# Will this change to a Trainium2 kernel pass its check?

The kernel runs 3 model parts in a row (switch, bloom560, glmedge) on the 8 cores of one Trainium2 chip. It is written with Tile and Bass and kept as a source tree under src/, which a build step joins into one file. The check builds it, runs it in the instruction-level simulator with the race detector on, and compares the outputs with a reference. The source before the change passes.

## The change

~~~diff
--- a/src/bloom560/outproj.py
+++ b/src/bloom560/outproj.py
@@ -21,7 +21,7 @@
     return ticks
 def norm(k, ticks):
     nc, a, pe, v, s, dve, act = k.nc, k.a, k.pe, k.nc.vector, k.nc.scalar, k.dve, k.act
-    warm(k, 3, 12)
+    warm(k, 3, 8)
     for i, (lo, hi) in enumerate(HALVES):
         pe.wait(v, ticks[i])
         last = v.bn_stats(out=a.st2[:, i, :], in_=a.ps[:, lo:hi])
@@ -37,16 +37,16 @@
     dve.wait(nc.tensor, first)
     act.wait(nc.tensor, second)
     ready = {}
-    for odd, bank, eng in ((0, 2, v), (1, 7, s)):
-        zt = a.bank(bank, dtype=BF)
-        for t in range(odd, KT, 2):
-            last = nc.tensor.transpose(zt[:, 64 * (t - odd) : 64 * (t - odd) + 128], a.z3[:, t::KT], a.ident[:])
+    for tiles, bank, eng in (((1, 4, 7), 7, s), ((0, 2, 3, 5, 6), 2, v)):
+        zt = a.bank(bank, dtype=BF).rearrange("p (i t) -> p i t", t=128)
+        for i, t in enumerate(tiles):
+            last = nc.tensor.transpose(zt[:, i, :], a.z3[:, t::KT], a.ident[:])
         pe.wait(eng, pe(last))
-        for t in range(odd, KT, 2):
-            tile, out, g, b = zt[:, 64 * (t - odd) : 64 * (t - odd) + 128], a.h3t[:, t, :], a.gm2f[:, t : t + 1], a.bm2f[:, t : t + 1]
-            if odd:
-                ready[t] = act, act(s.activation(out, tile, ACTF.Identity, bias=b, scale=g))
+        for i, t in enumerate(tiles):
+            out, g, b = a.h3t[:, t, :], a.gm2f[:, t : t + 1], a.bm2f[:, t : t + 1]
+            if eng is s:
+                ready[t] = act, act(s.activation(out, zt[:, i, :], ACTF.Identity, bias=b, scale=g))
             else:
-                ready[t] = dve, dve(v.tensor_scalar(out, tile, g, b, op0=ALU.mult, op1=ALU.add))
+                ready[t] = dve, dve(v.tensor_scalar(out, zt[:, i, :], g, b, op0=ALU.mult, op1=ALU.add))
     return ready
 
--- a/src/bloom560/sections.py
+++ b/src/bloom560/sections.py
@@ -54,7 +54,7 @@
         outproj.begin(k)
         warm(k, 2, 7)
         ticks = outproj.project(k)
-        k.pe.wait(nc.sync, ticks[1])
+        k.pe.wait(nc.sync, ticks[-1])
         loaded = glm_load.load_gate_up(k) | {"g": gain}
         ready = outproj.norm(k, ticks)
         glm_front.own_rows(k)
--- a/src/common/kernel.py
+++ b/src/common/kernel.py
@@ -13,8 +13,9 @@
         self.act, self.dve = Counter(tc, "act", nc.scalar), Counter(tc, "dve", nc.vector)
         self.pid = nc.vector.partition_id()
         self.half = self.pid % 2
+        self.half_t = nc.tensor.partition_id() % 2
     def find_half(self):
-        self.half_t, self.half_s = self.nc.tensor.partition_id() % 2, self.nc.scalar.partition_id() % 2
+        self.half_s = self.nc.scalar.partition_id() % 2
     def find_index(self):
         self.pid_sp = self.nc.sync.partition_id()
         self.half_sp = self.pid_sp % 2
--- a/src/common/warm.py
+++ b/src/common/warm.py
@@ -3,13 +3,14 @@
     out = k.a.bank(bank) if isinstance(bank, int) else bank
     for _ in range(n):
         k.nc.tensor.matmul(out, k.a.zeros[:, 0:128], k.a.zeros[:], start=True, stop=True)
-def touch(k, pe="", act="", dve="", bank=7):
+def touch(k, pe="", act="", dve="", bank=7, spare=6):
     nc, column = k.nc, k.a.first_column
     for name in pe.split():
         nc.tensor.matmul(k.a.bank(bank)[0:1, 0:1], column(name), k.a.zeros[:, 0:1], start=True, stop=True)
-    for names, eng, c in ((act, nc.scalar, k.act), (dve, nc.vector, k.dve)):
-        for name in names.split():
-            last = eng.activation(column(name), k.a.zeros[:, 0:1], ACTF.Copy) if eng is nc.scalar else eng.memset(column(name), 0.0)
-        if names:
-            c.wait(eng, c(last))
+    for names, eng, c, row in ((act, nc.scalar, k.act, 0), (dve, nc.vector, k.dve, 32)):
+        cells = [column(name) for name in names.split()] + [k.a.bank(spare)[row : row + 1, 0:1]]
+        for cell in cells:
+            rows = slice(0, 128) if cell.shape[0] == 128 else slice(row, row + 1)
+            last = eng.activation(cell, k.a.zeros[rows, 0:1], ACTF.Copy) if eng is nc.scalar else eng.memset(cell, 0.0)
+        c.wait(eng, c(last))
 
--- a/src/glmedge/sections.py
+++ b/src/glmedge/sections.py
@@ -9,7 +9,7 @@
         dve="ps gate3 hid3 part3",
     ):
         k.nc.scalar.preload_act_table_set("silu_and_others")
-        touch(k, pe="w3g own3 y1b", act="x4 gate3 part3")
+        touch(k, pe="w3g own3 y1b", act="x4 gate3 part3", spare=4)
         mlp.residual(k)
         warm(k, 3, 11)
         turned = mlp.turn(k)
@@ -18,7 +18,7 @@
         mlp.down(k, mlp.gate_up(k, turned))
 def finish(k):
     with section(k, "glm_sum", pe="ps same16 parts3 zeros", act="ps zeros y2b", dve="ps y2b"):
-        touch(k, pe="same16", act="y2b")
+        touch(k, pe="same16", act="y2b", spare=4)
         warm(k, 3, 12)
         k.pe.wait(k.nc.sync, mlp.add_up(k))
 
--- a/src/switch/sections.py
+++ b/src/switch/sections.py
@@ -16,10 +16,10 @@
         pool=constants.ALL + " gx2 bx2 wext2 v1 mix1",
     ):
         nc.scalar.preload_act_table_set(LN_EXP)
+        k.find_half()
         first = constants.begin(k)
         k.pool.wait(nc.tensor, first)
-        warm(k, 3, 14)
-        k.find_half()
+        warm(k, 3, 10)
         got_x = front.load_x(k, 0)
         got_c = columns.direct(k, a.ga1, "switch_g_a", 6)
         got_w = qkv.load_w(k, (qkv.K,))
@@ -106,7 +106,7 @@
         outproj.begin(k)
         rest(k, "mix1")
         bloom_load.load_up(k, (0, 1))
-        touch(k, pe="wo1", act="sent", dve="h1", bank=6)
+        touch(k, pe="wo1", act="sent", dve="h1", bank=6, spare=5)
         ticks = outproj.project(k)
         outproj.select(k, ticks)
         finished(k, k.act, "sent")
~~~

## Review

The diff gives touch in src/common/warm.py a spare bank, default 6, which it now writes from the scalar and vector engines. Which sections call touch or warm, and with which bank numbers, across src?

~~~text
$ grep -rnE 'touch\(|warm\(k|a\.bank\(|def bank|with section\(|find_half|half_t' src
src/bloom560/sections.py:12:    with section(
src/bloom560/sections.py:18:        touch(k, pe="comb", act="z2t", dve="y0b z2")
src/bloom560/sections.py:24:    with section(
src/bloom560/sections.py:32:        touch(k, pe="wqkv2", act="qa2 vt2 v2 p2", dve="k2 qb2 s2 mix2")
src/bloom560/sections.py:34:        warm(k, 3, 9)
src/bloom560/sections.py:44:    with section(
src/bloom560/sections.py:51:        touch(k, pe="wo2 wu2_0 wu2_3 wu2_6 wu2_2 wu2_7 wd2_0 wd2_1", act="hid2", dve="z3 h3t")
src/bloom560/sections.py:55:        warm(k, 2, 7)
src/bloom560/sections.py:69:        warm(k, 3, 10)
src/bloom560/mlp.py:9:        bank = a.bank(3 + g % 4)
src/bloom560/front.py:7:    warm(k, 4, 9)
src/bloom560/front.py:19:        zt = a.bank(2 + i, dtype=BF)[:, 0:384]
src/bloom560/outproj.py:24:    warm(k, 3, 12)
src/bloom560/outproj.py:41:        zt = a.bank(bank, dtype=BF)
src/bloom560/prepare.py:45:    pe.wait(v, pe(columns.turn(k, a.bank(7))))
src/bloom560/prepare.py:46:    warm(k, 3, 4)
src/bloom560/prepare.py:47:    cols = dve(v.tensor_copy(a.cols[:], a.bank(7).bitcast(BF)[:, 0 : columns.NT]))
src/bloom560/prepare.py:50:        out = a.bank(7)[:, m : m + 1]
src/bloom560/prepare.py:58:    dve.wait(v, dve(v.tensor_tensor(a.bias2[:, 0:3], a.bank(7)[:, 0:3], a.cols[:, at : at + 3], op=ALU.add)))
src/bloom560/qkv.py:13:        cols, bank, head_a, head_b = slice(512 * c, 512 * c + 512), a.bank(self.banks[m]), slice(0, 64), slice(64, 128)
src/bloom560/qkv.py:36:        vt = a.bank(self.banks[TURNED], dtype=BF)[:, 0:512]
src/switch/experts.py:8:        outs = {t: a.bank(bank)[:, 256 * (t % 2) : 256 * (t % 2) + SLOTS] for t in tiles}
src/switch/experts.py:25:        out, cols = a.bank((5, 6, 4, 7)[m % 4]), slice(128 * m, 128 * m + 128)
src/switch/experts.py:42:        first, second = a.bank(low)[:, 0 : hi - lo], a.bank(high)[:, 0 : hi - lo]
src/switch/experts.py:63:            out = a.bank(banks[h])[:, (hi - lo) * h * (lo > 0) : (hi - lo) * (h * (lo > 0) + 1)]
src/switch/experts.py:71:            k.act(nc.scalar.copy(a.back[:, :, lo:hi], a.bank(3).rearrange("p (h f) -> p h f", h=2)))
src/switch/fallback.py:9:    turned = a.bank(2, dtype=BF)[:, 0:768]
src/switch/fallback.py:20:        cols, out = slice(128 * m, 128 * m + 128), a.bank(3)
src/switch/sections.py:11:    with section(
src/switch/sections.py:21:        warm(k, 3, 14)
src/switch/sections.py:22:        k.find_half()
src/switch/sections.py:92:        warm(k, 0, 4)
src/switch/sections.py:95:    with section(
src/switch/sections.py:109:        touch(k, pe="wo1", act="sent", dve="h1", bank=6)
src/switch/sections.py:117:    with section(
src/switch/sections.py:124:        touch(k, pe="compact", act="hc relu1", dve="hid1")
src/switch/sections.py:125:        warm(k, 5, 2)
src/switch/sections.py:132:        warm(k, 5, 3)
src/switch/route.py:12:    nc, a, v, dve, ps = k.nc, k.a, k.nc.vector, k.dve, k.a.bank(7)
src/switch/route.py:16:    warm(k, 6, 9)
(82 lines in all)
~~~

Calls of touch stand in three section files, but 42 of 82 lines were not shown. Which bank uses, touch calls and half_t reads are in src/glmedge, whose two touches get spare=4 in the diff?

~~~text
$ grep -rnE 'touch\(|warm\(k|bank|section\(|half_t|a\.ps|ps\[|def ' src/glmedge
src/glmedge/sections.py:4:def feed(k):
src/glmedge/sections.py:5:    with section(
src/glmedge/sections.py:12:        touch(k, pe="w3g own3 y1b", act="x4 gate3 part3")
src/glmedge/sections.py:14:        warm(k, 3, 11)
src/glmedge/sections.py:17:        warm(k, 3, 3)
src/glmedge/sections.py:19:def finish(k):
src/glmedge/sections.py:20:    with section(k, "glm_sum", pe="ps same16 parts3 zeros", act="ps zeros y2b", dve="ps y2b"):
src/glmedge/sections.py:21:        touch(k, pe="same16", act="y2b")
src/glmedge/sections.py:22:        warm(k, 3, 12)
src/glmedge/mlp.py:5:def fold(k, loaded, name, tiles):
src/glmedge/mlp.py:20:def turn(k):
src/glmedge/mlp.py:23:    for half, bank in enumerate((5, 6)):
src/glmedge/mlp.py:24:        out = a.bank(bank, dtype=BF)[:, 0:512]
src/glmedge/mlp.py:30:def gate_up(k, turned):
src/glmedge/mlp.py:37:                out = a.bank(3 + 2 * i + first // 4)[:, 128 * (m % 4) : 128 * (m % 4) + 128]
src/glmedge/mlp.py:45:                gate = act(s.activation(a.gate3[:, lo:hi], a.bank(3 + first // 4)[:, 0 : hi - lo], ACTF.Silu))
src/glmedge/mlp.py:48:                ticks.append(dve(v.tensor_tensor(hid[:, lo:hi], a.gate3[:, lo:hi], a.bank(5 + first // 4)[:, 0 : hi - lo], op=ALU.mult)))
src/glmedge/mlp.py:50:def residual(k):
src/glmedge/mlp.py:53:        k.nc.tensor.matmul(a.bank(BANKS[n]), a.own3[0:32, :], a.y1b[0:32, 512 * (n % 2) : 512 * (n % 2) + 512], start=True, stop=False)
src/glmedge/mlp.py:54:def down(k, hid):
src/glmedge/mlp.py:59:            last = nc.tensor.matmul(a.bank(BANKS[n]), a.hid3[:, m, :], a.wd3[:, m, 512 * n : 512 * n + 512], start=False, stop=m == FT - 1)
src/glmedge/mlp.py:62:        c(copy(a.part3[:, 512 * n : 512 * n + 512], a.bank(BANKS[n])))
src/glmedge/mlp.py:63:def add_up(k):
src/glmedge/mlp.py:66:        cols, out = slice(512 * n, 512 * n + 512), a.bank(BANKS[n])[0:16, :]
src/glmedge/front.py:7:def constants(k):
src/glmedge/front.py:11:def own_rows(k):
src/glmedge/front.py:13:def round_rows(k, done):
src/glmedge/front.py:17:    one = dve(v.tensor_copy(a.y1b[:, lo:mid], a.ps[:, lo:mid]))
src/glmedge/front.py:22:    two = act(s.copy(a.y1b[:, mid:hi], a.ps[:, mid:hi]))
src/glmedge/front.py:30:def scale(k, two, rstd):
src/glmedge/load.py:1:def load_gain(k):
src/glmedge/load.py:4:def load_gate_up(k):
src/glmedge/load.py:10:def load_down(k):
~~~

The list shows gate_up writing PSUM banks 3 + 2*i + first//4, which reaches bank 4, and turn using banks 5 and 6. In src/glmedge/mlp.py, which wait orders the tensor engine's bank 4 writes after the scalar and vector writes that touch with spare=4 adds?

~~~text
$ cat -n src/glmedge/mlp.py | sed -n '1,75p'
1	from src.common.arena import BF
2	from src.common.kernel import ACTF, ALU
3	from src.glmedge.config import FT, KT
4	BANKS = (0, 1, 2, 7)
5	def fold(k, loaded, name, tiles):
6	    a, v, dve = k.a, k.nc.vector, k.dve
7	    if "g" in loaded:
8	        for ticket in loaded.pop("g"):
9	            v.wait_ge(*ticket)
10	        dve.wait(v, dve(v.tensor_copy(a.g3f[:], a.g3[:])))
11	    for ticket in loaded.pop(name, ()):
12	        v.wait_ge(*ticket)
13	    w = a.w3g if name == "gate" else a.w3u
14	    for t in tiles:
15	        last = v.tensor_scalar_mul(w[:, 0, t, :], w[:, 0, t, :], a.g3f[:, 0, t : t + 1])
16	    dve.wait(v, dve(last))
17	    for t in tiles:
18	        last = v.scalar_tensor_tensor(w[:, 0, t, :], w[:, 1, t, :], a.g3f[:, 1, t : t + 1], w[:, 0, t, :], op0=ALU.mult, op1=ALU.add)
19	    dve(last)
20	def turn(k):
21	    nc, a, act = k.nc, k.a, k.act
22	    ticks = []
23	    for half, bank in enumerate((5, 6)):
24	        out = a.bank(bank, dtype=BF)[:, 0:512]
25	        for t in range(4):
26	            last = nc.tensor.transpose(out[:, 128 * t : 128 * t + 128], a.x4n[:, 4 * half + t :: KT], a.ident[:])
27	        k.pe.wait(nc.scalar, k.pe(last))
28	        ticks.append(act(nc.scalar.copy(a.x4[:, 4 * half : 4 * half + 4, :], out.rearrange("p (k r) -> p k r", k=4))))
29	    return ticks
30	def gate_up(k, turned):
31	    nc, a, pe, v, s, dve, act = k.nc, k.a, k.pe, k.nc.vector, k.nc.scalar, k.dve, k.act
32	    hid = a.hid3[:].rearrange("p m t -> p (m t)")
33	    ticks = []
34	    for i, w in enumerate((a.w3g, a.w3u)):
35	        for first, n in ((0, 4), (4, 2)):
36	            for m in range(first, first + n):
37	                out = a.bank(3 + 2 * i + first // 4)[:, 128 * (m % 4) : 128 * (m % 4) + 128]
38	                for t in range(KT):
39	                    act.wait(nc.tensor, turned[i or t // 4])
40	                    last = nc.tensor.matmul(out, w[:, 0, t, 128 * m : 128 * m + 128], a.x4[:, t, :], start=t == 0, stop=t == KT - 1)
41	            tick = pe(last)
42	            pe.wait(v if i else s, tick)
43	            lo, hi = 128 * first, 128 * (first + n)
44	            if i == 0:
45	                gate = act(s.activation(a.gate3[:, lo:hi], a.bank(3 + first // 4)[:, 0 : hi - lo], ACTF.Silu))
46	            else:
47	                act.wait(v, gate)
48	                ticks.append(dve(v.tensor_tensor(hid[:, lo:hi], a.gate3[:, lo:hi], a.bank(5 + first // 4)[:, 0 : hi - lo], op=ALU.mult)))
49	    return ticks
50	def residual(k):
51	    a = k.a
52	    for n in range(4):
53	        k.nc.tensor.matmul(a.bank(BANKS[n]), a.own3[0:32, :], a.y1b[0:32, 512 * (n % 2) : 512 * (n % 2) + 512], start=True, stop=False)
54	def down(k, hid):
55	    nc, a, pe = k.nc, k.a, k.pe
56	    for n in range(4):
57	        for m in range(FT):
58	            k.dve.wait(nc.tensor, hid[m // 4])
59	            last = nc.tensor.matmul(a.bank(BANKS[n]), a.hid3[:, m, :], a.wd3[:, m, 512 * n : 512 * n + 512], start=False, stop=m == FT - 1)
60	        eng, c, copy = (nc.vector, k.dve, nc.vector.tensor_copy) if n % 2 else (nc.scalar, k.act, nc.scalar.copy)
61	        pe.wait(eng, pe(last))
62	        c(copy(a.part3[:, 512 * n : 512 * n + 512], a.bank(BANKS[n])))
63	def add_up(k):
64	    nc, a, pe = k.nc, k.a, k.pe
65	    for n in range(4):
66	        cols, out = slice(512 * n, 512 * n + 512), a.bank(BANKS[n])[0:16, :]
67	        tick = pe(nc.tensor.matmul(out, a.same16[:], a.parts3[:, cols], start=True, stop=True))
68	        eng, c, copy = (nc.vector, k.dve, nc.vector.tensor_copy) if n % 2 else (nc.scalar, k.act, nc.scalar.copy)
69	        pe.wait(eng, tick)
70	        c(copy(a.y2b[0:16, cols], out))
71	    return tick
~~~

In src/glmedge/mlp.py lines 37-40 the bank 4 matmuls wait on the act counter, turned, which lies behind the scalar touch; those lines show no wait for the vector memset. In src/glmedge/sections.py, does any line between touch and gate_up tie the tensor or scalar engine to the vector engine?

~~~text
$ cat -n src/glmedge/sections.py | sed -n '1,30p'
1	from src.common.order import section
2	from src.common.warm import touch, warm
3	from src.glmedge import mlp
4	def feed(k):
5	    with section(
6	        k, "glm_mlp",
7	        pe="ps w3g w3u x4n x4 own3 y1b hid3 wd3 zeros ident",
8	        act="ps zeros gate3 part3 x4",
9	        dve="ps gate3 hid3 part3",
10	    ):
11	        k.nc.scalar.preload_act_table_set("silu_and_others")
12	        touch(k, pe="w3g own3 y1b", act="x4 gate3 part3")
13	        mlp.residual(k)
14	        warm(k, 3, 11)
15	        turned = mlp.turn(k)
16	        k.pe.wait(k.nc.sync, k.pe.n)
17	        warm(k, 3, 3)
18	        mlp.down(k, mlp.gate_up(k, turned))
19	def finish(k):
20	    with section(k, "glm_sum", pe="ps same16 parts3 zeros", act="ps zeros y2b", dve="ps y2b"):
21	        touch(k, pe="same16", act="y2b")
22	        warm(k, 3, 12)
23	        k.pe.wait(k.nc.sync, mlp.add_up(k))
~~~

In touch, the diff's memset cell is waited on by c.wait(eng, c(last)) alone, and the glm feed section starts in src/glmedge/sections.py line 5. Which lines across src define section, Counter, the bank placement and the first_column helper?

~~~text
$ grep -rnE 'def (section|bank|first_column|wait|__call__|__init__|rest|finished)|class |x4n|glm_feed|glm_edge\.|feed\(k|def own_rows|"ps"' src
src/bloom560/sections.py:21:        finished(k, k.dve, "z2t", "ps")
src/bloom560/sections.py:42:def feed(k):
src/bloom560/attention.py:3:class Attention(Units):
src/bloom560/attention.py:7:    def __init__(self, k, projections):
src/bloom560/attention.py:12:    def wait_for(self, c, *what):
src/bloom560/qkv.py:5:class Projection:
src/bloom560/qkv.py:6:    def __init__(self, k, c, banks):
src/switch/front.py:12:class Tokens:
src/switch/front.py:13:    def __init__(self, k, got):
src/switch/front.py:15:    def wait(self, engine, *key):
src/switch/attention.py:4:class Attention(Units):
src/switch/attention.py:7:    def __init__(self, k, tokens, ones, ready):
src/switch/attention.py:52:class Shifted:
src/switch/attention.py:53:    def __init__(self, tile, at):
src/schedule.py:26:        bloom.feed(k)
src/schedule.py:27:        exchange(k, [(a.x4n[:], a.z4[1:32:2, :])], repeat="R j f -> S (R j) f")
src/schedule.py:29:        glm.feed(k)
src/common/arena.py:14:class Arena:
src/common/arena.py:15:    def __init__(self, tc, *plans):
src/common/arena.py:25:        self.ps = nc.alloc_psum_tensor("ps", [128, 4096], F32)
src/common/arena.py:26:    def first_column(self, name):
src/common/arena.py:31:    def bank(self, b, n=1, dtype=F32):
src/common/stream.py:2:class Stream:
src/common/stream.py:3:    def __init__(self, tc):
src/common/stream.py:22:def rest(k, name):
src/common/order.py:2:class Counter:
src/common/order.py:3:    def __init__(self, tc, name, engine):
src/common/order.py:6:    def __call__(self, ins, by=1):
src/common/order.py:10:    def wait(self, engine, tick):
src/common/order.py:16:def finished(k, counter, *names):
src/common/order.py:19:def section(k, name, **uses):
src/common/exchange.py:29:class Rows:
src/common/exchange.py:30:    def __init__(self, k, tile, every, out):
src/common/softmax.py:13:class Units:
src/common/softmax.py:16:    def __init__(self, k):
src/common/softmax.py:18:    def wait(self, engine, *key):
src/common/kernel.py:7:class Kernel:
src/common/kernel.py:8:    def __init__(self, tc, ins, outs, arena):
src/build.py:43:class Module:
src/build.py:44:    def __init__(self, name):
(46 lines in all)
~~~

src/glmedge/sections.py lines 11-18 hold no vector wait for the tensor engine between touch and gate_up; a tie through x4n and section entry remains open. What do section and Counter in src/common/order.py order, between sections and between engines inside one?

~~~text
$ cat -n src/common/order.py | sed -n '1,50p'
1	from contextlib import contextmanager
2	class Counter:
3	    def __init__(self, tc, name, engine):
4	        self.sem, self.engine, self.n = tc.alloc_semaphore(name), engine, 0
5	        self.seen = {}
6	    def __call__(self, ins, by=1):
7	        ins.then_inc(self.sem, by)
8	        self.n += by
9	        return self.n
10	    def wait(self, engine, tick):
11	        if tick > self.seen.get(engine, 0):
12	            engine.wait_ge(self.sem, tick)
13	            self.seen[engine] = tick
14	    def reset(self):
15	        self.n, self.seen = 0, {}
16	def finished(k, counter, *names):
17	    k.early.setdefault((counter.sem, counter.n), []).extend(getattr(k.a, x)[:] for x in names)
18	@contextmanager
19	def section(k, name, **uses):
20	    counters = dict(pe=k.pe, act=k.act, dve=k.dve, pool=k.pool)
21	    for c in counters.values():
22	        c.reset()
23	    k.stream.reset()
24	    k.early, done = {}, {}
25	    with k.tc.tile_critical(name=name, done=done):
26	        yield
27	        for which, names in uses.items():
28	            c = counters[which]
29	            assert c.n, (name, which)
30	            done.setdefault((c.sem, c.n), []).extend(getattr(k.a, x)[:] for x in names.split())
31	        for key, tensors in (*k.early.items(), *k.stream.done.items()):
32	            done.setdefault(key, []).extend(tensors)
~~~

src/common/order.py lines 19-32 reset the counters and the stream and record finish counts around tile_critical, with no wait between engines inside a section. So the vector memset of bank 4 appears unordered with the gate matmuls; by what rule does the race detector judge two such accesses?

~~~text
$ grep -rnE '[Rr]ace detect|happens.before|vector clock|data race|race condition|detect_race|race_detect' docs
(library or docs, not printed)
~~~

docs/trainium-docs/memories/02-psum.md lines 189 and 206 came up, saying that unordered accesses by two engines to one bank and 32-partition quadrant are reported whatever the bytes. What exceptions or ordering conditions do the surrounding lines give, deciding rows 0 and 32 of the diff's touch?

~~~text
$ cat -n docs/trainium-docs/memories/02-psum.md | sed -n '176,222p'
(library or docs, not printed)
~~~

By line 206 of that page the simulator's race detector raises PsumBankConflict when two engines' accesses to one bank and 32-partition quadrant are unordered. The hazards are glm bank 4 row 32, bank 6 under default spare, bank 5 in switch, the sync wait on ticks[-1] and the regrouped transposes. In src/bloom560/sections.py, what follows each touch with default spare 6?

~~~text
$ cat -n src/bloom560/sections.py | sed -n '10,75p'
10	from src.switch import combine
11	def begin(k):
12	    with section(
13	        k, "bloom_norm",
14	        pe="ps comb back_in ident z2 zeros",
15	        act="ps zeros y0b mv2 z2t",
16	        dve="y0b st2 mv2 z2 qa2 qb2 v2",
17	    ):
18	        touch(k, pe="comb", act="z2t", dve="y0b z2")
19	        k.act.wait(k.nc.scalar, k.act(k.nc.scalar.activation(k.a.y0b[:, 767:768], k.a.zeros[:, 0:1], ACTF.Copy)))
20	        front.norm(k, *combine.combine(k))
21	        finished(k, k.dve, "z2t", "ps")
22	        prepare.pad(k)
23	def attend(k):
24	    with section(
25	        k, "bloom_attention",
26	        pe="ps ident vrows wraw2 ba2 wext2 bx2 wqkv2 zall2_0 zall2_1 vt2 qa2 qb2 k2 p2 pt2 v2 nat2 zeros",
27	        act="ps zeros bias2 qa2 vt2 v2 s2 negm2 p2 pt2 mix2",
28	        dve="ps cols bias2 qb2 k2 alibi2 negm2 s2 pt2 rec2 nat2 mix2",
29	        pool="strip3",
30	    ):
31	        glm_front.constants(k)
32	        touch(k, pe="wqkv2", act="qa2 vt2 v2 p2", dve="k2 qb2 s2 mix2")
33	        biases = prepare.biases(k)
34	        warm(k, 3, 9)
35	        rest(k, "z2t")
36	        load.load_up(k, (6,))
37	        k.dve.wait(k.nc.sync, biases)
38	        load.load_up(k, (2, 7))
39	        load.load_row_biases(k)
40	        load.load_down(k, range(4))
41	        attention.attention(k, biases)
42	def feed(k):
43	    nc = k.nc
44	    with section(
45	        k, "bloom_mlp",
46	        pe="ps zeros ones brow2 ident y0b got2 wo2 z3 h3t hid2 y1b " + " ".join(f"wd2_{i}" for i in range(8)),
47	        act="ps zeros mv2 shift2 z3 h3t gm2f bm2f hid2 cols r3",
48	        dve="g3 g3f w3u",
49	    ):
50	        gain = glm_load.load_gain(k)
51	        touch(k, pe="wo2 wu2_0 wu2_3 wu2_6 wu2_2 wu2_7 wd2_0 wd2_1", act="hid2", dve="z3 h3t")
52	        rest(k, "mix2")
53	        late = load.load_down(k, range(4, 8))
54	        outproj.begin(k)
55	        warm(k, 2, 7)
56	        ticks = outproj.project(k)
57	        k.pe.wait(nc.sync, ticks[1])
58	        loaded = glm_load.load_gate_up(k) | {"g": gain}
59	        ready = outproj.norm(k, ticks)
60	        glm_front.own_rows(k)
61	        finished(k, k.dve, "own3")
62	        gelu = mlp.up(k, ready)
63	        finished(k, k.pe, *(f"wu2_{i}" for i in range(8)))
64	        k.pe.wait(nc.sync, k.pe.n)
65	        glm_load.load_down(k)
66	        nc.scalar.preload_act_table_set(LN_EXP)
67	        glm_mlp.fold(k, loaded, "gate", range(8))
68	        done = mlp.down(k, gelu, late)
69	        warm(k, 3, 10)
70	        glm_front.scale(k, *glm_front.round_rows(k, done))
71	        finished(k, k.dve, *"ps st2 mv2 shift2 z3 h3t gm2f bm2f junk3 r3 strip3 w3g z4".split())
72	        glm_mlp.fold(k, loaded, "up", range(8))
~~~

In src/bloom560/sections.py, warm bank 3 follows the touch at line 32 and warm bank 2 that at line 51. In src/bloom560/outproj.py, which ticks does project return, and do the regrouped transposes keep their waits and banks?

~~~text
$ cat -n src/bloom560/outproj.py | sed -n '1,55p'
1	from src.bloom560.config import EPS, KT
2	from src.common.arena import BF
3	from src.common.kernel import ACTF, ALU
4	from src.common.warm import warm
5	HALVES = ((0, 512), (512, 1024))
6	def row_bias(k, i, lo, start=False):
7	    return k.nc.tensor.matmul(k.a.ps[:, lo : lo + 512], k.a.ones[0:1, :], k.a.brow2[0:1, i, lo : lo + 512], start=start, stop=False, skip_group_check=True)
8	def begin(k):
9	    nc, a = k.nc, k.a
10	    for lo, _ in HALVES:
11	        row_bias(k, 0, lo, start=True)
12	    for lo, hi, at in ((0, 512, 0), (512, 768, 512), (768, 1024, 0)):
13	        nc.tensor.matmul(a.ps[:, lo:hi], a.ident[:], a.y0b[:, at : at + hi - lo], start=False, stop=False, skip_group_check=True)
14	def project(k):
15	    nc, a = k.nc, k.a
16	    ticks = []
17	    for lo, hi in HALVES:
18	        for r in range(8):
19	            last = nc.tensor.matmul(a.ps[:, lo:hi], a.got2[:, r, :], a.wo2[:, r, lo:hi], start=False, stop=r == 7, skip_group_check=True)
20	        ticks.append(k.pe(last))
21	    return ticks
22	def norm(k, ticks):
23	    nc, a, pe, v, s, dve, act = k.nc, k.a, k.pe, k.nc.vector, k.nc.scalar, k.dve, k.act
24	    warm(k, 3, 12)
25	    for i, (lo, hi) in enumerate(HALVES):
26	        pe.wait(v, ticks[i])
27	        last = v.bn_stats(out=a.st2[:, i, :], in_=a.ps[:, lo:hi])
28	    dve.wait(v, dve(last))
29	    dve.wait(s, dve(v.bn_aggr(out=a.mv2[:], in_=a.st2[:, 0:2, :])))
30	    act.wait(s, act(s.activation(a.mv2[:, 1:2], a.mv2[:, 1:2], ACTF.Ln, bias=EPS)))
31	    rstd = act(s.activation(a.mv2[:, 1:2], a.mv2[:, 1:2], ACTF.Exp, scale=-0.5))
32	    act.wait(v, rstd)
33	    shift = dve(v.scalar_tensor_tensor(a.shift2[:], a.mv2[:, 0:1], -1.0, a.mv2[:, 1:2], op0=ALU.mult, op1=ALU.mult))
34	    first = dve(v.tensor_scalar(a.z3[:, 0:512], a.ps[:, 0:512], a.mv2[:, 0:1], a.mv2[:, 1:2], op0=ALU.subtract, op1=ALU.mult))
35	    dve.wait(s, shift)
36	    second = act(s.activation(a.z3[:, 512:1024], a.ps[:, 512:1024], ACTF.Identity, bias=a.shift2[:], scale=a.mv2[:, 1:2]))
37	    dve.wait(nc.tensor, first)
38	    act.wait(nc.tensor, second)
39	    ready = {}
40	    for odd, bank, eng in ((0, 2, v), (1, 7, s)):
41	        zt = a.bank(bank, dtype=BF)
42	        for t in range(odd, KT, 2):
43	            last = nc.tensor.transpose(zt[:, 64 * (t - odd) : 64 * (t - odd) + 128], a.z3[:, t::KT], a.ident[:])
44	        pe.wait(eng, pe(last))
45	        for t in range(odd, KT, 2):
46	            tile, out, g, b = zt[:, 64 * (t - odd) : 64 * (t - odd) + 128], a.h3t[:, t, :], a.gm2f[:, t : t + 1], a.bm2f[:, t : t + 1]
47	            if odd:
48	                ready[t] = act, act(s.activation(out, tile, ACTF.Identity, bias=b, scale=g))
49	            else:
50	                ready[t] = dve, dve(v.tensor_scalar(out, tile, g, b, op0=ALU.mult, op1=ALU.add))
51	    return ready
~~~

project returns two ticks, so ticks[-1] is ticks[1]; lines 37-38 make the tensor engine wait for vector and scalar before the transposes into banks 2 and 7, and before later matmuls. In src/switch/sections.py, what stands around the touch that gets spare=5?

~~~text
$ cat -n src/switch/sections.py | sed -n '92,140p'
92	        warm(k, 0, 4)
93	def dispatch(k):
94	    a = k.a
95	    with section(
96	        k, "switch_dispatch",
97	        pe="ps ident selg compact xo got1 wo1 sel h1 rhl zeros below mown mexp ones mall blocks nrowb",
98	        act="ps zeros junk_s rr",
99	        dve="ps gown gownf mown rank sel pos16 selg gall mall mine mexp nrow nrowb cnt ncmax row16 same16 counti gm1 gm1f val compact count comb expand h1 rr rhl",
100	    ):
101	        route.sender(k)
102	        route.counts(k)
103	        finished(k, k.dve, "flag")
104	        constants.build_rows(k)
105	        k.dve(k.nc.vector.tensor_copy(a.gm1f[:], a.gm1[:]))
106	        outproj.begin(k)
107	        rest(k, "mix1")
108	        bloom_load.load_up(k, (0, 1))
109	        touch(k, pe="wo1", act="sent", dve="h1", bank=6)
110	        ticks = outproj.project(k)
111	        outproj.select(k, ticks)
112	        finished(k, k.act, "sent")
113	        finished(k, k.dve, "sent")
114	        route.turn(k, route.receiver(k))
115	def expert(k):
116	    nc, a = k.nc, k.a
117	    with section(
118	        k, "switch_experts",
119	        pe="ps sent_in compact hc w_e_gate w_e_up hid1 w_e_down expand eo zeros",
120	        act="ps zeros gm1f hc relu1 eo back wraw2 ga2f wqkv2",
121	        dve="ps gm1f hc relu1 hid1 eo back alibi2 slope2 ga2 gx2 gm2 bm2 ga2f gx2f gm2f bm2f wqkv2 wext2",
122	        pool="hid1 alibi2",
123	    ):
124	        touch(k, pe="compact", act="hc relu1", dve="hid1")
125	        warm(k, 5, 2)
126	        tail = k.pool(nc.gpsimd.memset(a.hid1[:, :, experts.SLOTS :], 0.0))
127	        rest(k, "sent")
128	        got_down = load.load_expert(k, "down")
129	        bloom_load.load_out_projection(k)
130	        bloom_load.load_up(k, (3, 4, 5))
131	        ready = experts.compaction(k)
132	        warm(k, 5, 3)
133	        aside = prepare.alongside(k)
134	        hid = experts.gate_up(k, ready, aside)
135	        for _ in aside:
136	            pass
137	        experts.expand(k, hid, experts.down(k, hid, tail, got_down))
~~~

The spare=5 touch at src/switch/sections.py line 109 precedes outproj.project, whose switch file was not read, so bank 5 stays open. The touch at line 124 takes the default spare bank 6; in src/switch/experts.py, which waits stand before the tensor engine first writes bank 6?

~~~text
$ cat -n src/switch/experts.py | sed -n '1,40p'
1	from src.common.kernel import ACTF, ALU, chain
2	from src.switch.config import FT, KT, SLOTS
3	from src.switch.outproj import WIDE
4	def compaction(k):
5	    nc, a, pe = k.nc, k.a, k.pe
6	    ticks = []
7	    for bank, tiles in ((2, (0, 1)), (3, (2, 3)), (4, (4,)), (7, (5,))):
8	        outs = {t: a.bank(bank)[:, 256 * (t % 2) : 256 * (t % 2) + SLOTS] for t in tiles}
9	        for t in tiles:
10	            last = chain(nc, outs[t], ((a.sent_in[:, h, t::KT], a.compact[:, h, 0:SLOTS]) for h in range(2)))
11	        on_act = bank in (2, 4)
12	        eng, c = (nc.scalar, k.act) if on_act else (nc.vector, k.dve)
13	        pe.wait(eng, pe(last))
14	        for t in tiles:
15	            scale = a.gm1f[:, t : t + 1]
16	            ins = nc.scalar.activation(a.hc[:, t, :], outs[t], ACTF.Copy, scale=scale) if on_act else nc.vector.tensor_scalar_mul(a.hc[:, t, :], outs[t], scale)
17	            ticks.append((c, c(ins)))
18	    return ticks
19	def gate_up(k, ready, aside):
20	    nc, a, pe, dve, v, s = k.nc, k.a, k.pe, k.dve, k.nc.vector, k.nc.scalar
21	    ticks = []
22	    for c, tick in ready:
23	        c.wait(nc.tensor, tick)
24	    for m in range(FT):
25	        out, cols = a.bank((5, 6, 4, 7)[m % 4]), slice(128 * m, 128 * m + 128)
26	        if m >= 4:
27	            dve.wait(nc.tensor, ticks[m - 4])
28	        chain(nc, out[:, 0:SLOTS], ((a.w_e_gate[:, t, cols], a.hc[:, t, :]) for t in range(KT)))
29	        tick = pe(chain(nc, out[:, 256 : 256 + SLOTS], ((a.w_e_up[:, t, cols], a.hc[:, t, :]) for t in range(KT))))
30	        pe.wait(s, tick)
31	        if m >= 2:
32	            dve.wait(s, ticks[m - 2])
33	        k.act.wait(v, k.act(s.activation(a.relu1[:, m % 2, :], out[:, 0:SLOTS], ACTF.Relu)))
34	        ticks.append(dve(v.tensor_tensor(a.hid1[:, m, 0:SLOTS], a.relu1[:, m % 2, :], out[:, 256 : 256 + SLOTS], op=ALU.mult)))
35	        next(aside, None)
36	    return ticks
37	def down(k, hid, zeros, got):
38	    nc, a, pe = k.nc, k.a, k.pe
39	    k.pool.wait(nc.tensor, zeros)
40	    done = []
~~~

src/switch/experts.py lines 22-23 make the tensor engine wait for scalar and vector ticks before bank 6, which closes the touch at line 124. Bank 4 in glm_mlp has no such vector wait. Still open: bank 5 in switch_dispatch, bank 6 in bloom_norm and bloom_attention, and the early half_t and find_half. Does the check report the bank 4 pair?

## Verdict

1. The new touch always writes one PSUM cell from the scalar engine (row 0) and one from the vector engine (row 32) of the spare bank, even where dve is empty. The waits that touch issues have each of these two engines wait on its own counter.
2. In glm_mlp (src/glmedge/sections.py line 12) the spare is 4. Before the change that touch made no vector write.
3. gate_up (src/glmedge/mlp.py line 37) with i=0, first=4 writes bank 3+0+1=4. Its wait, line 39, is on act ticks from turn. Those follow the scalar touch, so row 0 is ordered.
4. Nothing orders the row 32 memset: residual, warm and turn contain no vector wait for the tensor or scalar engine. The first dve wait for the tensor engine is in down, line 58, after the bank 4 writes and the Silu read at line 45. order.py lines 19-32 add no order inside a section.
5. docs 02-psum.md says unordered accesses of two engines to one bank and quadrant are reported.
6. Closed: bank 6 in bloom_mlp (outproj.py lines 37-38) and in experts (lines 22-23); ticks[-1] equals ticks[1]; the regrouped transposes keep their waits; bank 4 in glm_sum, where warm uses 3 and add_up 0, 1, 2, 7.
7. Open: bank 5 in switch_dispatch, bank 6 in bloom_norm and bloom_attention, the early half_t and find_half. The memset against the bank 4 matmuls weighs most and likely fires as a data race.

Forecast: data race.

## The check

~~~text
tile_stack_switch_bloom560_glmedge.py: 40 modules, 1699 lines
E   concourse.bass_interp.WorkerRaceCondition: Worker process crashed during simulation: 1 (exit code 1), 2 (exit code 1), 3 (exit code 1), 4 (exit code 1), 5 (exit code 1), 6 (exit code 1), 7 (exit code 1), 8 (exit code 1)
E   Worker 1 raised bass_rust.PsumBankConflict: PSUM bank conflict (core 0): PE WRITE(ps) and the earlier DVE WRITE(ps) both use PSUM bank 4, partitions 32-63, and nothing orders them: the earlier instruction is DVE instruction #285 and engine PE is only synchronized with DVE instructions through #268. Two engines may not access one 2048-byte PSUM bank within the same 32-partition quadrant at the same time, reads included and whether or not their bytes overlap (here partitions 32-32 on DVE and 0-127 on PE): the bank is one single-ported RAM per partition and the hardware does not arbitrate. On trn2 the NEFF runs to completion and NRT reports TRAINIUM_NC_ERROR_TYPE_PSUM_COLLISION (NRT_EXEC_COMPLETED_WITH_ERR, code 1004), a colliding read can return corrupted data and a colliding Activation or DVE write is mostly dropped; measured for every pairing of a PE write, an Activation read or write and a DVE read or write in one block, clean across quadrants and across banks. Order the two with a semaphore wait, or put them on different banks. (neuron-cc's scheduler fences such pairs, in a pas
E   Prior Instruction I-3439 : DVE Memset wait:S[load1]>=80 out=[dt.float32@ps_set+133120:[[4096, 1], [1, 1]]] mode=Const constant=0  update:S[dve]++1 layer=timed_kernel
E   Current Instruction I-3508 :  PE Matmult out=[dt.float32@ps_set+2048:[[4096, 128], [1, 128]]] in=[dt.bfloat16@timed_kernel/x4_248_set:[[1024, 128], [1, 128]], dt.bfloat16@timed_kernel/w3g_237_set+512:[[12288, 128], [1, 128]]] start_tensor_calc=True stop_tensor_calc=False tile_size=(128, 128) tile_position=(0, 0)  layer=timed_kernel
E   Prior WRITE AP: PhysicalAccessPattern(ap=[[4096, 1], [1, 1]], offset=133120, dtype=dt.float32, dynamic_ap_info=None, memref='ps', memsetref='ps_set', shape_register=None, bass_ap=None)
E   Current WRITE AP: PhysicalAccessPattern(ap=[[4096, 128], [1, 128]], offset=2048, dtype=dt.float32, dynamic_ap_info=None, memref='ps', memsetref='ps_set', shape_register=None, bass_ap=None)
E   Prior Instruction Traceback:
E     File "test_sim_stack_switch_bloom560_glmedge.py", line 1161, in test_tile_stack_switch_bloom560_glmedge
E       _rtest()
E     File "test_sim_stack_switch_bloom560_glmedge.py", line 867, in test_tile_stack_switch_bloom560_glmedge
E       _ret = tile_stack_switch_bloom560_glmedge_kernel(tc, ins, outs)
E     File "src/main.py:29, in tile_stack_switch_bloom560_glmedge_kernel
E       schedule__run(k)
E     File "src/schedule.py:29, in schedule__run
E       glmedge_sections__feed(k)
E     File "src/glmedge/sections.py:12, in glmedge_sections__feed
E       common_warm__touch(k, pe="w3g own3 y1b", act="x4 gate3 part3", spare=4)
E     File "src/common/warm.py:14, in common_warm__touch
E       last = eng.activation(cell, k.a.zeros[rows, 0:1], common_kernel__ACTF.Copy) if eng is nc.scalar else eng.memset(cell, 0.0)
E   Current Instruction Traceback:
E     File "test_sim_stack_switch_bloom560_glmedge.py", line 1161, in test_tile_stack_switch_bloom560_glmedge
E       _rtest()
E     File "test_sim_stack_switch_bloom560_glmedge.py", line 867, in test_tile_stack_switch_bloom560_glmedge
E       _ret = tile_stack_switch_bloom560_glmedge_kernel(tc, ins, outs)
E     File "src/main.py:29, in tile_stack_switch_bloom560_glmedge_kernel
E       schedule__run(k)
E     File "src/schedule.py:29, in schedule__run
E       glmedge_sections__feed(k)
E     File "src/glmedge/sections.py:18, in glmedge_sections__feed
E       glmedge_mlp__down(k, glmedge_mlp__gate_up(k, turned))
E     File "src/glmedge/mlp.py:40, in glmedge_mlp__gate_up
E       last = nc.tensor.matmul(out, w[:, 0, t, 128 * m : 128 * m + 128], a.x4[:, t, :], start=t == 0, stop=t == glmedge_config__KT - 1)
E   (The other workers' errors are in this exception's `raised`, and on stderr.)
1 failed
~~~

## Finding the cause

The check reported the bank 4 pair: the vector memset of touch against the matmul at src/glmedge/mlp.py line 40, with no conflict in earlier sections in the printed part. Does check.log name any other pair of instructions or another site raised by the other workers?

~~~text
$ grep -rnE 'PsumBankConflict|RaceCondition|SemaphoreRace|Prior Instruction I|Current Instruction I|deadlock' check.log
445:E   concourse.bass_interp.WorkerRaceCondition: Worker process crashed during simulation: 1 (exit code 1), 2 (exit code 1), 3 (exit code 1), 4 (exit code 1), 5 (exit code 1), 6 (exit code 1), 7 (exit code 1), 8 (exit code 1)
446:E   Worker 1 raised bass_rust.PsumBankConflict: PSUM bank conflict (core 0): PE WRITE(ps) and the earlier DVE WRITE(ps) both use PSUM bank 4, partitions 32-63, and nothing orders them: the earlier instruction is DVE instruction #285 and engine PE is only synchronized with DVE instructions through #268. Two engines 
448:E   Prior Instruction I-3439 : DVE Memset wait:S[load1]>=80 out=[dt.float32@ps_set+133120:[[4096, 1], [1, 1]]] mode=Const constant=0  update:S[dve]++1 layer=timed_kernel
449:E   Current Instruction I-3508 :  PE Matmult out=[dt.float32@ps_set+2048:[[4096, 128], [1, 128]]] in=[dt.bfloat16@timed_kernel/x4_248_set:[[1024, 128], [1, 128]], dt.bfloat16@timed_kernel/w3g_237_set+512:[[12288, 128], [1, 128]]] start_tensor_calc=True stop_tensor_calc=False tile_size=(128, 128) tile_position=(0, 0
~~~

In check.log the matches quote the error of Worker 1 alone and name one pair, I-3439 against I-3508, and no other site. The patch makes the tensor engine wait for the vector counter before gate_up in src/glmedge/sections.py. Does the check then pass, or does it report another pair or a wrong output?

The message names the vector memset I-3439, from touch in src/common/warm.py, and the gate matmul I-3508 at src/glmedge/mlp.py line 40, both in PSUM bank 4, partitions 32-63. The changed touch always adds a vector write at row 32 of the spare bank, also when dve is empty, as at src/glmedge/sections.py line 12, where the diff sets spare=4. That memset raises the dve counter to 1, but the vector engine itself is its only waiter there. gate_up reaches bank 4 with i=0 and first=4 after waiting on act ticks, line 39; the first dve wait of the tensor engine in this section is in down, line 58. So the added memset and the matmul have no order.

~~~diff
--- a/src/glmedge/sections.py
+++ b/src/glmedge/sections.py
@@ -15,6 +15,7 @@
         turned = mlp.turn(k)
         k.pe.wait(k.nc.sync, k.pe.n)
         warm(k, 3, 3)
+        k.dve.wait(k.nc.tensor, k.dve.n)
         mlp.down(k, mlp.gate_up(k, turned))
 def finish(k):
     with section(k, "glm_sum", pe="ps same16 parts3 zeros", act="ps zeros y2b", dve="ps y2b"):
~~~

The check likely passes. At the added line the dve count is 1, raised by the memset, so the tensor engine waits for it before bank 4, and the Silu read follows through the pe tick. The later hid ticks are above 1, so down still waits. No cycle is expected.

~~~text
tile_stack_switch_bloom560_glmedge.py: 40 modules, 1700 lines
Relative error of output 0 in the simulator: 4.361e-03
Relative error of output 1 in the simulator: 7.084e-03
Relative error of output 2 in the simulator: 8.276e-03
1 passed
~~~

## Why

The changed touch in src/common/warm.py always adds a vector memset at row 32 of the spare bank, even where dve is empty. In glm_mlp (src/glmedge/sections.py line 12) the spare is bank 4, which gate_up writes with i=0, first=4. Before those matmuls src/glmedge/mlp.py line 39 has the tensor engine wait on the act counter, which does not cover the memset; the section's first dve wait for that engine stood in down, line 58. The check raised PsumBankConflict for memset I-3439 and matmul I-3508; adding the dve wait before gate_up, alone, made it pass.

In these runs the vector memset of bank 4 in glm_mlp failed against the gate matmuls with the act wait before them, and passed with a dve wait added; the source before the change, which has no such memset, passed too.

Read before the verdict: src/glmedge/mlp.py:1-75, src/glmedge/sections.py:1-30, src/common/order.py:1-50, docs/trainium-docs/memories/02-psum.md:176-222, src/bloom560/sections.py:10-75, src/bloom560/outproj.py:1-55, src/switch/sections.py:92-140, src/switch/experts.py:1-40.
